# Will this change to a Trainium2 kernel pass its check?

The kernel runs 3 model parts in a row (pe, gru, lumina) on the 8 cores of one Trainium2 chip. It is written with Tile and Bass and kept as a source tree under src/, which a build step joins into one file. The check builds it, runs it in the instruction-level simulator with the race detector on, and compares the outputs with a reference. The source before the change passes.

## The change

~~~diff
--- a/src/gru/layer.py
+++ b/src/gru/layer.py
@@ -27,5 +27,5 @@
     steps.run(k, g, entry.spread, entry.last, between)
     tables.use(k, tables.ATTENTION)
     late = output.rows(k, g, 4, 2, 0, [(k.dve, g.mul_n[5])], sb.g_y1[:, 1])
-    return g, late, lambda: output.rows(k, g, 0, 4, 2, [(k.act, g.sig_z[5])], sb.g_y1[:, 0])
+    return g, late, lambda: output.rows(k, g, 0, 4, 3, [], sb.g_y1[:, 0])
 
--- a/src/gru/plan.py
+++ b/src/gru/plan.py
@@ -5,20 +5,20 @@
 ROWS = (
     ("g_w_in", W0, (P, 6, 2304), BF, "down", "gru"),
     ("g_w_back", W0 + 27648, (P, 6, 2304), BF, "down", "gru"),
-    ("g_w_o", W0 + 55296, (P, 6, 768), BF, "down", "gru_out"),
+    ("g_w_o", W0 + 55296, (P, 6, 768), BF, "down", "l_wo"),
     ("g_h", G0, (P, 2, 192), F32, "down", "gru"),
     ("g_hb", G0 + 1536, (P, 192), BF, "down", "gru"),
     ("g_hT", G0 + 1920, (P, 6, 7, 32), BF, "down", "gru_out"),
     ("g_xT", G0 + 4608, (P, 6, 6, 32), BF, "down", "gru_out"),
     ("g_b_in", G0 + 6912, (1, 2304), BF, "down", "gru"),
-    ("g_b_o", G0 + 11520, (1, 768), BF, "down", "gru_out"),
+    ("g_b_o", G0 + 11520, (1, 768), BF, "down", "l_wo"),
     ("g_r", A0 + 25856, (P, 192), F32, "gru", "gru"),
     ("g_z", A0 + 26624, (P, 192), F32, "gru", "gru"),
     ("g_xn", A0 + 34688, (P, 2, 192), F32, "gru", "gru"),
     ("g_u", A0 + 28160, (P, 192), F32, "gru", "gru"),
     ("g_t", A0 + 28928, (P, 192), F32, "gru", "gru"),
     ("g_n", A0 + 29696, (P, 192), F32, "gru", "gru"),
-    ("g_hC", A0 + 33536, (P, 6, 6, 16), BF, "gru", "gru_out"),
-    ("g_y1", A0 + 30464, (P, 2, 768), BF, "gru", "l_in"),
+    ("g_hC", A0 + 33536, (P, 6, 6, 16), BF, "gru", "l_wo"),
+    ("g_y1", A0 + 30464, (P, 2, 768), BF, "gru", "l_wo"),
 )
 
--- a/src/lumina/layer.py
+++ b/src/lumina/layer.py
@@ -1,7 +1,7 @@
 from src.common import tables
 from src.common.warm import warm
 from src.lumina import attention, enter, load, mlp, mod, output, project
-BANK_SPARE = 7
+BANK_SPARE = 2
 def prefetch_early(k):
     for key, out, in_ in load.projection_weights(k):
         k.stream.push(key, out, in_, [(k.pe, k.up_done[7])])
@@ -14,8 +14,7 @@
         self.batch, self.mark = enter.load_angles(k), None
     def make(self, k):
         self.mark = enter.tables(k, self.batch)
-def heads(k, angles):
-    ones = enter.blank(k)
+def heads(k, angles, ones):
     warm(k, BANK_SPARE, 8)
     h = enter.spread(k, mod.gains(k))
     turns, v = project.run(k, h, angles, ones)
--- a/src/lumina/mlp.py
+++ b/src/lumina/mlp.py
@@ -23,7 +23,7 @@
         k.dve.after(k.act, silu[j])
         hid[j] = k.dve.mark(nc.vector.tensor_mul(sb.l_hid[:, j], sb.l_sg[:, j % 2], up))
     return hid
-def run(k, x2_mark, sent):
+def run(k, x2_mark):
     nc, sb = k.nc, k.sb
     hid = hidden(k)
     k.stream.wait(k.pe, "l_down")
@@ -35,7 +35,7 @@
         for j in range(HC):
             k.pe.after(k.dve, hid[j])
             inst = nc.tensor.matmul(ps, lhsT=sb.l_w_down[:, j, m * P : (m + 1) * P], rhs=sb.l_hid[:, j], start=(j == 0), stop=(j == HC - 1))
-        spreads.append(reduce.spread(k, m, ps, k.pe.mark(inst), sent))
+        spreads.append(reduce.spread(k, m, ps, k.pe.mark(inst)))
     reduce.exchange(k, "ff", spreads, "h2")
     ff, mark = reduce.total(k, "ff", BANK_SUM, [])
     gate = mod.vector(k, GATE_M, 0, KC).unsqueeze(2).broadcast_to([P, KC, OWN])
--- a/src/lumina/output.py
+++ b/src/lumina/output.py
@@ -18,7 +18,7 @@
             k.pe.after(*spreads[m - 4])
         nc.tensor.matmul(ps, lhsT=sb.l_w_o[:, 0, cols], rhs=sb.l_mix[:, 0], start=True, stop=False)
         mark = k.pe.mark(nc.tensor.matmul(ps, lhsT=sb.l_w_o[0:64, 1, cols], rhs=sb.l_mix[0:64, 1], start=False, stop=True))
-        spreads.append(reduce.spread(k, m, ps, mark, 0))
+        spreads.append(reduce.spread(k, m, ps, mark))
     reduce.exchange(k, "att", spreads, "nall")
 def finish(k, x_mark):
     nc, sb = k.nc, k.sb
--- a/src/lumina/plan.py
+++ b/src/lumina/plan.py
@@ -58,12 +58,10 @@
     ("l_y", V0 + 29696, (P, 12, 32), BF, "l_down", "end"),
     ("l_yn", V0 + 30464, (32, 1536), BF, "l_down", "end"),
 )
-HEADS_USE = (
-    "k_mats", "k_eps", "k_minus", "v_cols", "l_mod", "l_g1", "l_g2", "l_nall", "l_hT", "l_cosT", "l_sinT",
-    "l_sq", "l_rs", "l_ln", "l_qg", "l_t1", "l_t2", "l_qa", "l_ka", "l_va", "l_PT", "l_lnr", "l_rl", "l_m2", "l_mix", "l_send", "l_recv", "l_w_qkv",
-    "l_w_o", "l_w_gate", "l_w_up", "l_w_down",
+MIDDLE_USE = (
+    "k_mats", "k_eps", "pe_y0", "g_w_o", "g_hC", "g_b_o", "g_y1", "l_mod", "l_g2", "l_recv", "l_x2", "l_xT", "l_x2b", "l_c", "l_sq2", "l_rstd",
+    "l_h2", "l_h2all",
 )
-MIDDLE_USE = ("k_mats", "k_eps", "l_mod", "l_g2", "l_recv", "l_x2", "l_xT", "l_x2b", "l_c", "l_sq2", "l_rstd", "l_h2", "l_h2all")
 TAIL_USE = (
     "k_mats", "l_mod", "l_recv", "l_x2", "l_h2all", "l_w_gate", "l_w_up", "l_w_down", "l_sg", "l_hid", "l_send", "l_c2", "l_y", "l_yn",
 )
--- a/src/lumina/reduce.py
+++ b/src/lumina/reduce.py
@@ -1,14 +1,14 @@
 from src.lumina.config import KC, OWN
-def spread(k, m, ps, mark, free):
+def spread(k, m, ps, mark):
     dst, src = k.sb.l_send[:, :, m], ps.rearrange("p (s t) -> p s t", t=OWN)
     line, copy = ((k.act, k.nc.scalar.copy), (k.dve, k.nc.vector.tensor_copy))[m % 2]
     line.after(k.pe, mark)
-    k.x.departed(line, free)
+    k.x.departed(line, k.send_free)
     return line, line.mark(copy(dst, src))
 def exchange(k, key, spreads, behind):
     for line, mark in spreads[-2:]:
         k.pool.after(line, mark)
-    k.x.scatter(key, k.sb.l_recv[:, :, :], k.sb.l_send[:, :, :, :].rearrange("p s m t -> p s (m t)"), (k.pool, behind))
+    k.send_free = k.x.scatter(key, k.sb.l_recv[:, :, :], k.sb.l_send[:, :, :, :].rearrange("p s m t -> p s (m t)"), (k.pool, behind))
 def total(k, key, bank, free):
     ps = k.sb.bank(bank)[:, 0 : KC * OWN]
     k.x.arrived(k.pe, key)
--- a/src/main.py
+++ b/src/main.py
@@ -16,7 +16,7 @@
         self.pe, self.act, self.dve = Line(tc, nc.tensor, "pe"), Line(tc, nc.scalar, "act"), Line(tc, nc.vector, "dve")
         self.pool, self.sp = Line(tc, nc.gpsimd, "pool"), Line(tc, nc.sync, "sp")
         self.stream, self.x = Stream(tc, self.sp), Exchange(tc, nc)
-        self.up_done = {}
+        self.up_done, self.send_free = {}, 0
         self.sb = Arena(tc.nc, [*consts.ROWS, *vectors.ROWS, *pe_plan.ROWS, *gru_plan.ROWS, *lumina_plan.ROWS])
         consts.name_matrices(self.sb)
 def input_shard_spec():
--- a/src/pe/plan.py
+++ b/src/pe/plan.py
@@ -40,7 +40,7 @@
     ("pe_h2", A0 + 15360, (P, 8, 160), BF, "wo", "up"),
     ("pe_rstd", A0 + 17920, (P, 2, 160), F32, "wo", "wo"),
     ("pe_hid", A0 + 29184, (P, 32, 160), BF, "up", "down"),
-    ("pe_y0", A0 + 19200, (P, 8, 160), BF, "down", "gru_out"),
+    ("pe_y0", A0 + 19200, (P, 8, 160), BF, "down", "l_wo"),
     ("pe_y0n", A0 + 21760, (P, 2, 1024), BF, "down", "gru_out"),
 )
 
--- a/src/schedule.py
+++ b/src/schedule.py
@@ -18,26 +18,26 @@
         angles = lumina.Angles(k)
         g, late, early = gru.run(k, entry)
         x = enter.norm_and_send(k, g, late)
+        ones = enter.blank(k)
         wide, narrow = mlp.rows(k, y)
+        k.pe.after(k.dve, narrow)
+        angles.make(k)
         k.x.arrived(k.pool, "nall")
         y0.send(k, 0, 128, sb.pe_y0n[:, 0], (k.act, wide))
         y0.send(k, 128, 32, sb.pe_y0n[0:32, 1], (k.dve, narrow))
+        lumina.prefetch_late(k)
+        lumina.heads(k, angles.mark, ones)
+        y0.arrived(k, k.sp)
+    with passage(k, "middle", plan.MIDDLE_USE, (y1,)):
         y1.send(k, 64, 32, sb.g_y1[0:32, 1], (k.act, late))
         y1.send(k, 0, 64, sb.g_y1[0:64, 0], (k.act, early()))
-        angles.make(k)
-    with passage(k, "heads", plan.HEADS_USE, (y0, y1)):
-        lumina.prefetch_late(k)
-        lumina.heads(k, angles.mark)
+        x2 = lumina.middle(k, x)
         y1.arrived(k, k.sp)
-        y0.arrived(k, k.sp)
-    y1.store(k, k.outs[1], 6, 0)
-    with passage(k, "middle", plan.MIDDLE_USE):
-        x2 = lumina.middle(k, x)
-        sent = k.x.sent
         k.x.arrived(k.sp, "h2")
     y0.store(k, k.outs[0], 10, 0)
+    y1.store(k, k.outs[1], 6, 0)
     with passage(k, "tail", plan.TAIL_USE, (y2,)):
-        rows = mlp_of_lumina.run(k, x2, sent)
+        rows = mlp_of_lumina.run(k, x2)
         y2.send(k, 0, 32, sb.l_yn[:, :], *rows)
         k.x.departed(k.pool, k.x.sent)
         y2.arrived(k, k.sp)
~~~

## Review

The diff moves y1 sends from the passage before heads into the middle passage, merges heads into that earlier passage, and lengthens lifetimes of pe_y0, g_w_o, g_hC, g_b_o and g_y1. The hunk in src/schedule.py is the start: which passages, use lists and exchange counts surround the moved calls in the old file?

~~~text
$ cat -n src/schedule.py | sed -n '1,60p'
1	from concourse import mybir
2	from src.common.results import Rows
3	from src.common.sections import passage, trunk
4	from src.gru import layer as gru
5	from src.lumina import enter, plan
6	from src.lumina import layer as lumina
7	from src.lumina import mlp as mlp_of_lumina
8	from src.pe import layer as pe
9	from src.pe import mlp
10	def run(k):
11	    with k.tc.manual_schedule(engines={mybir.EngineType.SP}):
12	        stages(k)
13	def stages(k):
14	    sb = k.sb
15	    y0, y1, y2 = Rows(k, "y0", 160, 1024), Rows(k, "y1", 96, 768), Rows(k, "y2", 32, 1536)
16	    with trunk(k, "trunk"):
17	        y, entry = pe.run(k)
18	        angles = lumina.Angles(k)
19	        g, late, early = gru.run(k, entry)
20	        x = enter.norm_and_send(k, g, late)
21	        wide, narrow = mlp.rows(k, y)
22	        k.x.arrived(k.pool, "nall")
23	        y0.send(k, 0, 128, sb.pe_y0n[:, 0], (k.act, wide))
24	        y0.send(k, 128, 32, sb.pe_y0n[0:32, 1], (k.dve, narrow))
25	        y1.send(k, 64, 32, sb.g_y1[0:32, 1], (k.act, late))
26	        y1.send(k, 0, 64, sb.g_y1[0:64, 0], (k.act, early()))
27	        angles.make(k)
28	    with passage(k, "heads", plan.HEADS_USE, (y0, y1)):
29	        lumina.prefetch_late(k)
30	        lumina.heads(k, angles.mark)
31	        y1.arrived(k, k.sp)
32	        y0.arrived(k, k.sp)
33	    y1.store(k, k.outs[1], 6, 0)
34	    with passage(k, "middle", plan.MIDDLE_USE):
35	        x2 = lumina.middle(k, x)
36	        sent = k.x.sent
37	        k.x.arrived(k.sp, "h2")
38	    y0.store(k, k.outs[0], 10, 0)
39	    with passage(k, "tail", plan.TAIL_USE, (y2,)):
40	        rows = mlp_of_lumina.run(k, x2, sent)
41	        y2.send(k, 0, 32, sb.l_yn[:, :], *rows)
42	        k.x.departed(k.pool, k.x.sent)
43	        y2.arrived(k, k.sp)
44	    y2.store(k, k.outs[2], 2, 0)
~~~

The old file runs trunk, heads, middle and tail; heads listed y0 and y1 as its fourth argument, and the change puts heads into trunk and gives y1 to middle. Imported in src/schedule.py lines 2 and 3: where are passage, trunk and Rows defined, and where are send and departed?

~~~text
$ grep -rnE 'def (passage|trunk|send|arrived|departed|scatter|store|push|wait|after|mark|bank|warm|rows|blank)\b|class ' src
src/main.py:11:class Kern:
src/pe/first.py:8:def blank(k):
src/pe/norm.py:5:class Norm:
src/pe/norm.py:16:def rows(k, s, t):
src/pe/layer.py:10:class Loads:
src/pe/mlp.py:50:def rows(k, y):
src/pe/project.py:29:class Chunks:
src/pe/attention.py:9:class State:
src/gru/output.py:3:def rows(k, g, first, steps, bank, free, out):
src/gru/layer.py:16:class Entry:
src/gru/steps.py:7:class Steps:
src/common/warm.py:1:def warm(k, bank, count):
src/common/arena.py:16:class Arena:
src/common/arena.py:31:    def bank(self, first, count=1):
src/common/sections.py:2:def trunk(k, name):
src/common/sections.py:5:def passage(k, name, uses, rows=()):
src/common/lines.py:1:class Line:
src/common/lines.py:7:    def mark(self, inst):
src/common/lines.py:15:    def after(self, line, value):
src/common/lines.py:19:class Batch:
src/common/stream.py:2:class Stream:
src/common/stream.py:8:    def push(self, key, out, in_, free=()):
src/common/stream.py:17:    def wait(self, line, key):
src/common/results.py:3:class Rows:
src/common/results.py:8:    def send(self, k, at, n, src, *ready):
src/common/results.py:14:    def arrived(self, k, line):
src/common/results.py:19:    def store(self, k, out, blocks, first):
src/common/rope.py:2:class Tables:
src/common/rope.py:25:class Turn:
src/common/exchange.py:1:class Exchange:
src/common/exchange.py:6:    def send(self, key, dst, src, behind=None, **pattern):
src/common/exchange.py:16:    def scatter(self, key, dst, src, behind=None):
src/common/exchange.py:18:    def arrived(self, line, key):
src/common/exchange.py:23:    def departed(self, line, sent):
src/common/softmax.py:2:class Pass:
src/build.py:43:class Module:
src/build.py:112:            self.edit(n.lineno, line.index(n.name.encode(), line.index(b"class " if isinstance(n, ast.ClassDef) else b"def ", n.col_offset) + 4), n.name, self.prefix + n.name)
src/lumina/layer.py:12:class Angles:
src/lumina/mod.py:31:def send(k, mark, past):
src/lumina/enter.py:47:def blank(k):
(41 lines in all)
~~~

Those lines placed passage and trunk in src/common/sections.py, departed in src/common/exchange.py, send in src/common/exchange.py and src/common/results.py, and rows at line 3 of src/gru/output.py. They did not show how use lists are treated. The diff moves the early rows to bank 3 with an empty wait list, so which banks, tiles and engines does rows use, and what waits remain?

~~~text
$ cat -n src/gru/output.py | sed -n '1,30p'
1	from src.common.names import P
2	from src.gru.config import FIRST_BLOCK, KC, SEQ, UNITS
3	def rows(k, g, first, steps, bank, free, out):
4	    nc, sb = k.nc, k.sb
5	    n, x0 = steps * SEQ, SEQ * (FIRST_BLOCK + first)
6	    ps = sb.bank(bank, 2)[0:n]
7	    for line, mark in free:
8	        k.pe.after(line, mark)
9	    k.pe.after(k.dve, g.compact[first + steps - 1])
10	    for i in range(8):
11	        k.stream.wait(k.pe, f"g_w_o{i}")
12	    for at, width in ((0, 512), (512, 256)):
13	        cols = slice(at, at + width)
14	        for c in range(KC):
15	            lhs = sb.g_hC[:, c, first : first + steps].rearrange("p s b -> p (s b)")
16	            nc.tensor.matmul(ps[:, cols], lhsT=lhs, rhs=sb.g_w_o[:, c, cols], start=(c == 0), stop=False)
17	        for c in range(at // P, (at + width) // P):
18	            nc.tensor.matmul(ps[:, c * P : (c + 1) * P], lhsT=sb.pe_y0[:, c, x0 : x0 + n], rhs=sb.k_ident[:, :], start=False, stop=False)
19	        inst = nc.tensor.matmul(ps[:, cols], lhsT=sb.k_ones[0:1, 0:n], rhs=sb.g_b_o[:, cols], start=False, stop=True)
20	    k.act.after(k.pe, k.pe.mark(inst))
21	    return k.act.mark(nc.scalar.copy(out[0:n], ps[:, 0:UNITS]))
~~~

Rows runs on banks 3 and 4 after the change, waits for the DVE mark compact[3] and g_w_o loads, reads g_hC, g_w_o, pe_y0 and g_b_o, and ACT copies out. Since these tiles now live until l_wo, what else does the plan hunk's file src/lumina/plan.py place in those bytes, and with which life names?

~~~text
$ cat -n src/lumina/plan.py | sed -n '1,72p'
1	from src.common.names import BF, F32, P
2	from src.pe.plan import A0
3	W0 = 68608
4	V0 = 4096
5	L0, L1 = A0, A0 + 29184 + 18048
6	ROWS = (
7	    ("l_w_qkv", W0, (P, 12, 576), BF, "down", "l_qkv"),
8	    ("l_w_o", W0 + 13824, (P, 2, 1536), BF, "down", "l_wo"),
9	    ("l_w_mod0", A0 + 29184, (P, 12, 640), BF, "wo", "wo"),
10	    ("l_w_mod3", A0 + 44544, (P, 12, 128), BF, "wo", "wo"),
11	    ("l_w_mod1", 4096, (P, 12, 256), BF, "att", "wo"),
12	    ("l_w_mod2", A0 + 20736, (P, 12, 128), BF, "wo", "wo"),
13	    ("l_w_gate", W0 + 47616, (P, 12, 512), BF, "gru", "l_ff"),
14	    ("l_w_up", W0 + 59904, (P, 12, 512), BF, "gru", "l_ff"),
15	    ("l_w_down", W0 + 72192, (P, 4, 1536), BF, "gru", "l_down"),
16	    ("l_silu", 3264, (P, 12), BF, "start", "wo"),
17	    ("l_modown", 3296, (P, 9), F32, "start", "gru"),
18	    ("l_mod", 3360, (P, 8, 9), F32, "start", "end"),
19	    ("l_g1", 3648, (P, 12), F32, "start", "end"),
20	    ("l_g2", 3712, (P, 12), F32, "start", "end"),
21	    ("l_th", 3776, (P, 12), F32, "start", "gru"),
22	    ("l_c0", 3872, (P, 12), F32, "start", "gru"),
23	    ("l_n", L0, (P, 768), BF, "l_in", "l_in"),
24	    ("l_nT", L0 + 1536, (P, 6, 32), BF, "l_in", "l_in"),
25	    ("l_nall", L0 + 7680, (P, 8, 6, 32), BF, "up", "l_in"),
26	    ("l_xT", L1, (P, 6, 32), BF, "l_in", "l_wo"),
27	    ("l_angx", W0 + 84480, (P, 8, 2, 32, 2), BF, "gru", "l_in"),
28	    ("l_angn", W0 + 86528, (P, 2, 2, 32), BF, "gru", "l_in"),
29	    ("l_cosT", W0 + 86784, (P, 256), BF, "gru", "l_qkv"),
30	    ("l_sinT", W0 + 87296, (P, 256), BF, "gru", "l_qkv"),
31	    ("l_recv", V0, (P, 8, 384), BF, "l_in", "l_down"),
32	    ("l_h2all", V0 + 6144, (P, 8, 12, 32), BF, "l_in", "l_ff"),
33	    ("l_hT", V0 + 12288, (P, 12, 256), BF, "l_in", "l_qkv"),
34	    ("l_sq", V0 + 18432, (P, 3, 256), BF, "l_qkv", "l_qkv"),
35	    ("l_rs", V0 + 19968, (P, 3, 256), F32, "l_qkv", "l_qkv"),
36	    ("l_ln", V0 + 23040, (P, 3, 256), F32, "l_qkv", "l_qkv"),
37	    ("l_qg", V0 + 26112, (P, 3, 256), BF, "l_qkv", "l_qkv"),
38	    ("l_t1", V0 + 27648, (P, 3, 256), BF, "l_qkv", "l_qkv"),
39	    ("l_t2", V0 + 29184, (P, 3, 256), BF, "l_qkv", "l_qkv"),
40	    ("l_qa", V0 + 30720, (P, 3, 256), BF, "l_in", "l_att"),
41	    ("l_ka", V0 + 32256, (P, 3, 256), BF, "l_in", "l_att"),
42	    ("l_va", V0 + 33792, (P, 2, 3, 128), BF, "l_in", "l_att"),
43	    ("l_PT", V0 + 35328, (P, 3, 2, 256), BF, "l_att", "l_att"),
44	    ("l_lnr", V0 + 38400, (P, 2, 256), F32, "l_att", "l_att"),
45	    ("l_rl", V0 + 40448, (P, 2, 256), F32, "l_att", "l_att"),
46	    ("l_m2", V0 + 42496, (P, 6), BF, "l_att", "l_att"),
47	    ("l_mix", V0 + 42528, (P, 2, 256), BF, "l_att", "l_wo"),
48	    ("l_send", V0 + 43552, (P, 8, 12, 32), BF, "l_wo", "l_down"),
49	    ("l_x2", V0 + 18432, (P, 12, 32), F32, "l_wo", "l_down"),
50	    ("l_x2b", V0 + 19968, (P, 12, 32), BF, "l_wo", "l_wo"),
51	    ("l_c", V0 + 20736, (P, 12, 32), F32, "l_wo", "l_wo"),
52	    ("l_sq2", V0 + 22272, (P, 12, 32), BF, "l_wo", "l_wo"),
53	    ("l_rstd", V0 + 23040, (P, 2, 32), F32, "l_wo", "l_wo"),
54	    ("l_h2", V0 + 23296, (P, 12, 32), BF, "l_wo", "l_wo"),
55	    ("l_hid", V0 + 24064, (P, 4, 256), BF, "l_ff", "l_down"),
56	    ("l_sg", V0 + 26112, (P, 2, 256), F32, "l_ff", "l_ff"),
57	    ("l_c2", V0 + 28160, (P, 12, 32), F32, "l_down", "l_down"),
58	    ("l_y", V0 + 29696, (P, 12, 32), BF, "l_down", "end"),
59	    ("l_yn", V0 + 30464, (32, 1536), BF, "l_down", "end"),
60	)
61	HEADS_USE = (
62	    "k_mats", "k_eps", "k_minus", "v_cols", "l_mod", "l_g1", "l_g2", "l_nall", "l_hT", "l_cosT", "l_sinT",
63	    "l_sq", "l_rs", "l_ln", "l_qg", "l_t1", "l_t2", "l_qa", "l_ka", "l_va", "l_PT", "l_lnr", "l_rl", "l_m2", "l_mix", "l_send", "l_recv", "l_w_qkv",
64	    "l_w_o", "l_w_gate", "l_w_up", "l_w_down",
65	)
66	MIDDLE_USE = ("k_mats", "k_eps", "l_mod", "l_g2", "l_recv", "l_x2", "l_xT", "l_x2b", "l_c", "l_sq2", "l_rstd", "l_h2", "l_h2all")
67	TAIL_USE = (
68	    "k_mats", "l_mod", "l_recv", "l_x2", "l_h2all", "l_w_gate", "l_w_up", "l_w_down", "l_sg", "l_hid", "l_send", "l_c2", "l_y", "l_yn",
69	)
~~~

In src/lumina/plan.py l_w_gate runs from W0+47616 with 12288 bytes and l_w_up from W0+59904, with W0 68608; g_w_o begins at the W0+55296 of its own file. Is the GRU's W0 the same number, and where is A0?

~~~text
$ grep -rnE '^(A0|W0|G0|V0|L0|[A-Z0, ]+) = |import .*[AGW]0|g_w_o|l_w_(gate|up|down)|stream\.push|up_done' src
src/main.py:10:EIGHT = ("core_a", "core_b", "hbm")
src/main.py:19:        self.up_done = {}
src/pe/first.py:4:PRODUCTS = {5: 0, 9: 1, 11: 2}
src/pe/first.py:5:ANGLES = {6: 0, 8: 1, 10: 2}
src/pe/first.py:6:ROTATE = {9: 0, 11: 1, 13: 2}
src/pe/first.py:7:IDLE = {2: 10, 3: 3, 4: 3, 5: 3, 10: 2}
src/pe/config.py:2:TOKENS, WIDTH, HIDDEN = 1280, 1024, 4096
src/pe/config.py:3:KC = WIDTH // P
src/pe/config.py:4:HEAD = 64
src/pe/config.py:5:TILES = TOKENS // P
src/pe/config.py:6:OWN = TOKENS // CORES
src/pe/config.py:7:SLOTS = 16
src/pe/config.py:8:EPS = 1e-5
src/pe/config.py:9:SCALE = 0.125
src/pe/config.py:10:CHUNKS = ((0, 4, 0, 512, 64, 0), (4, 4, 512, 512, 64, 64), (8, 2, 1024, 256, 32, 128))
src/pe/output.py:4:BANKS = (0, 1, 2, 3)
src/pe/layer.py:30:        k.stream.push(key, out, in_)
src/pe/layer.py:35:        k.stream.push(key, out, in_, [(k.dve, k.norms.rows[TILES - 1])])
src/pe/layer.py:37:        k.stream.push(key, out, in_, [(k.pe, projected.last)])
src/pe/layer.py:46:        k.stream.push(key, out, in_, [free])
src/pe/layer.py:48:    k.stream.push(*mod_loads[3], [(k.dve, x_mark)])
src/pe/mlp.py:5:HC = HIDDEN // P
src/pe/mlp.py:6:BANKS = (0, 1, 2, 3, 6, 7, 4, 5)
src/pe/mlp.py:24:            k.up_done[j // 4] = k.pe.n
src/pe/plan.py:5:ROWS = (
src/pe/attention.py:4:PIECES = ((0, 640), (640, 640))
src/pe/attention.py:6:JOBS = [(j, h) for j in range(len(CHUNKS)) for h in range(2)]
src/pe/attention.py:7:LEAD = 1
src/pe/attention.py:8:LATER = (1, 3)
src/gru/config.py:1:STEPS, SEQ, UNITS = 6, 16, 768
src/gru/config.py:2:GROUPS, EACH = 4, 192
src/gru/config.py:3:KC = 6
src/gru/output.py:11:        k.stream.wait(k.pe, f"g_w_o{i}")
src/gru/output.py:16:            nc.tensor.matmul(ps[:, cols], lhsT=lhs, rhs=sb.g_w_o[:, c, cols], start=(c == 0), stop=False)
src/gru/layer.py:6:    up = k.up_done
src/gru/layer.py:9:            k.stream.push(key, out, in_, [(k.pe, mark)])
src/gru/plan.py:2:from src.pe.plan import A0
src/gru/plan.py:3:W0 = 4096
src/gru/plan.py:4:G0 = A0 + 29184 + 10240
src/gru/plan.py:5:ROWS = (
(92 lines in all)
~~~

The grep showed W0 = 4096 in src/gru/plan.py line 3, so g_w_o covers bytes 59392 to 68608, below the lumina W0 and above the end of l_send at 53792; A0 was not shown. The early rows on banks 3 and 4 have an empty wait list, and the output hunk's loop comes just before; which banks does src/lumina/output.py use, and who reads them?

~~~text
$ cat -n src/lumina/output.py | sed -n '1,60p'
1	from src.common import norm
2	from src.common.names import ALU, P
3	from src.common.warm import warm
4	from src.lumina import mod, reduce
5	from src.lumina.config import GATE_A, KC, OWN, SHIFT_M, TOKENS, WIDTH, XC
6	BANKS, BANK_SUM, BANKS_NORM, BANK_SPARE = (0, 1, 2, 6), 7, (3, 4), 5
7	def partials(k, mixed):
8	    nc, sb = k.nc, k.sb
9	    spreads = []
10	    for h in range(3):
11	        k.pe.after(k.dve, mixed[h])
12	    for i in range(2):
13	        k.stream.wait(k.pe, f"l_w_o{i}")
14	    for m in range(KC):
15	        ps = sb.bank(BANKS[m % 4])[:, 0:TOKENS]
16	        cols = slice(m * P, (m + 1) * P)
17	        if m >= 4:
18	            k.pe.after(*spreads[m - 4])
19	        nc.tensor.matmul(ps, lhsT=sb.l_w_o[:, 0, cols], rhs=sb.l_mix[:, 0], start=True, stop=False)
20	        mark = k.pe.mark(nc.tensor.matmul(ps, lhsT=sb.l_w_o[0:64, 1, cols], rhs=sb.l_mix[0:64, 1], start=False, stop=True))
21	        spreads.append(reduce.spread(k, m, ps, mark, 0))
22	    reduce.exchange(k, "att", spreads, "nall")
23	def finish(k, x_mark):
24	    nc, sb = k.nc, k.sb
25	    warm(k, BANK_SPARE, 20)
26	    att, mark = reduce.total(k, "att", BANK_SUM, [])
27	    gate = mod.vector(k, GATE_A, 0, KC).unsqueeze(2).broadcast_to([P, KC, OWN])
28	    k.dve.after(k.pe, mark)
29	    k.dve.chain(nc.vector.tensor_mul(sb.l_x2[:, :, :], att, gate))
30	    twice = sb.l_xT[:, :, :].rearrange("p c t -> p (c t)").unsqueeze(1).broadcast_to([P, 2, XC * OWN])
31	    x2 = sb.l_x2[:, :, :].rearrange("p (two c) t -> p two (c t)", two=2)
32	    k.dve.after(k.act, x_mark)
33	    k.dve.mark(nc.vector.tensor_tensor(out=sb.l_x2b[:, :, :].rearrange("p (two c) t -> p two (c t)", two=2), in0=x2, in1=twice, op=ALU.add))
34	    x2_mark = k.dve.mark(nc.vector.tensor_tensor(out=x2, in0=x2, in1=twice, op=ALU.add))
35	    h2 = norm.short_norm(
36	        k, x2_mark, sb.l_x2[:, :, :], sb.l_x2b[:, :, :], sb.l_c[:, :, :], sb.l_sq2[:, :, :], sb.l_rstd[:, 1], sb.l_rstd[:, 0], KC, OWN, WIDTH,
37	        sb.k_eps[:, 1:2], BANKS_NORM, sb.l_h2[:, :, :], sb.l_g2[:, :], mod.vector(k, SHIFT_M, 0, KC), lambda i: warm(k, BANK_SPARE, (3, 5)[i]),
38	    )
39	    k.pool.after(k.dve, h2)
40	    k.x.gather("h2", sb.l_h2all[:, :, :, :].rearrange("p r c t -> p r (c t)"), sb.l_h2[:, :, :].rearrange("p c t -> p (c t)"), (k.pool, "att"))
41	    warm(k, BANK_SPARE, 16)
42	    return x2_mark
~~~

In src/lumina/output.py partials uses banks 0, 1, 2, 6, while finish sums in bank 7 and hands banks 3 and 4 to short_norm, the same banks that the early rows fill and ACT then reads. The call is at line 35. On which mark does PE write these banks in src/common/norm.py, and does it come after the ACT copy?

~~~text
$ cat -n src/common/norm.py | sed -n '1,60p'
1	from src.common.names import ACT, ALU, P
2	def affine(k, line, out, x, scale, shift):
3	    if line is k.act:
4	        return line.mark(k.nc.scalar.activation(out=out, in_=x, func=ACT.Identity, scale=scale, bias=shift))
5	    return line.mark(k.nc.vector.tensor_scalar(out=out, in0=x, scalar1=scale, scalar2=shift, op0=ALU.mult, op1=ALU.add))
6	def sums(k, parts, bank, n):
7	    ps = k.sb.bank(bank)[:, 0:n]
8	    for i, (part, line, mark) in enumerate(parts):
9	        k.pe.after(line, mark)
10	        inst = k.nc.tensor.matmul(ps, lhsT=k.sb.k_ones[:, :], rhs=part, start=(i == 0), stop=(i == len(parts) - 1))
11	    return k.pe.mark(inst)
12	def root(k, bank, n, mark, width, eps, ln, rstd):
13	    nc = k.nc
14	    k.act.after(k.pe, mark)
15	    m = k.act.mark(nc.scalar.activation(out=ln, in_=k.sb.bank(bank)[:, 0:n], func=ACT.Ln, scale=1.0 / width, bias=eps))
16	    k.act.after(k.act, m)
17	    m = k.act.mark(nc.scalar.activation(out=rstd, in_=ln, func=ACT.Exp, scale=-0.5))
18	    return m
19	def feature_norm(k, x, x_mark, parts, c, sq, ln, rstd, chunks, n, width, eps, banks, out, gain, bias, idle=None):
20	    nc, sb = k.nc, k.sb
21	    total = sums(k, parts, banks[0], n)
22	    mean = sb.bank(banks[0])[:, 0:n].unsqueeze(1).broadcast_to([P, chunks, n])
23	    k.dve.after(k.pe, total)
24	    k.dve.after(k.dve, x_mark)
25	    centred = k.dve.mark(nc.vector.scalar_tensor_tensor(out=c, in0=mean, scalar=-1.0 / width, in1=x, op0=ALU.mult, op1=ALU.add))
26	    if idle:
27	        idle(0)
28	    k.act.after(k.dve, centred)
29	    half = chunks // 2
30	    squares = []
31	    for a, b in ((0, half), (half, chunks)):
32	        m = k.act.mark(nc.scalar.activation(out=sq[:, a:b], in_=c[:, a:b], func=ACT.Square))
33	        squares += [(sq[:, i], k.act, m) for i in range(a, b)]
34	    total = sums(k, squares, banks[1], n)
35	    if idle:
36	        idle(1)
37	    m = root(k, banks[1], n, total, width, eps, ln, rstd)
38	    k.dve.after(k.act, m)
39	    k.dve.after(k.dve, centred)
40	    m = k.dve.chain(nc.vector.tensor_mul(c, c, rstd.unsqueeze(1).broadcast_to([P, chunks, n])))
41	    k.act.after(k.dve, m)
42	    marks = [(line, affine(k, line, out[:, i], c[:, i], gain(i), bias(i))) for i, line in ((i, (k.dve, k.act)[i % 2]) for i in range(chunks))]
43	    return marks[-2:]
44	def short_norm(k, x_mark, x, xb, c, sq, ln, rstd, chunks, n, width, eps, banks, out, gain, bias, idle):
45	    nc, sb = k.nc, k.sb
46	    wide = lambda column: column.unsqueeze(2).broadcast_to([P, chunks, n])
47	    row = lambda ap: ap.unsqueeze(1).broadcast_to([P, chunks, n])
48	    total = sums(k, [(xb[:, i], k.dve, x_mark - 1) for i in range(chunks)], banks[0], n)
49	    idle(0)
50	    k.dve.after(k.pe, total)
51	    k.dve.after(k.dve, x_mark)
52	    centred = k.dve.chain(nc.vector.scalar_tensor_tensor(out=c, in0=row(sb.bank(banks[0])[:, 0:n]), scalar=-1.0 / width, in1=x, op0=ALU.mult, op1=ALU.add))
53	    k.act.after(k.dve, centred)
54	    squared = k.act.mark(nc.scalar.activation(out=sq, in_=c, func=ACT.Square))
55	    total = sums(k, [(sq[:, i], k.act, squared) for i in range(chunks)], banks[1], n)
56	    idle(1)
57	    m = root(k, banks[1], n, total, width, eps, ln, rstd)
58	    k.dve.after(k.act, squared)
59	    k.dve.chain(nc.vector.tensor_mul(c, c, wide(gain)))
60	    k.dve.after(k.act, m)
~~~

Yes for banks, no for order: short_norm lines 48 and 55 write bank 3 after DVE mark x2_mark - 1 and bank 4 after the ACT mark squared; ACT is in line behind the copy for bank 4, but bank 3 shows no such wait. Hazard one is that write. The others are bank 2 in warm, send_free, the moved ones and the lives. What do heads and middle in src/lumina/layer.py add?

~~~text
$ cat -n src/lumina/layer.py | sed -n '1,40p'
1	from src.common import tables
2	from src.common.warm import warm
3	from src.lumina import attention, enter, load, mlp, mod, output, project
4	BANK_SPARE = 7
5	def prefetch_early(k):
6	    for key, out, in_ in load.projection_weights(k):
7	        k.stream.push(key, out, in_, [(k.pe, k.up_done[7])])
8	def prefetch_late(k):
9	    k.x.arrived(k.sp, "nall")
10	    for key, out, in_ in load.mlp_weights(k):
11	        k.stream.push(key, out, in_, [(k.pe, k.down_done)])
12	class Angles:
13	    def __init__(self, k):
14	        self.batch, self.mark = enter.load_angles(k), None
15	    def make(self, k):
16	        self.mark = enter.tables(k, self.batch)
17	def heads(k, angles):
18	    ones = enter.blank(k)
19	    warm(k, BANK_SPARE, 8)
20	    h = enter.spread(k, mod.gains(k))
21	    turns, v = project.run(k, h, angles, ones)
22	    return output.partials(k, attention.run(k, turns, v))
23	def middle(k, x):
24	    x2 = output.finish(k, x)
25	    tables.use(k, tables.SILU)
26	    return x2
~~~

With the banks of rows and short_norm overlapping, the wait that could order ACT's copy with PE's write to bank 3 depends on what after and mark do on a Line, the class that the grep placed in src/common/lines.py. Does after wait on a count per engine pair, and does mark carry anything further?

~~~text
$ cat -n src/common/lines.py | sed -n '1,40p'
1	class Line:
2	    def __init__(self, tc, engine, name):
3	        self.e, self.name = engine, name
4	        self.sem = tc.alloc_semaphore(f"line_{name}")
5	        self.n = 0
6	        self.seen = {}
7	    def mark(self, inst):
8	        inst.then_inc(self.sem, 1)
9	        self.n += 1
10	        return self.n
11	    def chain(self, inst):
12	        value = self.mark(inst)
13	        self.after(self, value)
14	        return value
15	    def after(self, line, value):
16	        if value and self.seen.get(line.name, 0) < value:
17	            self.e.wait_ge(line.sem, value)
18	            self.seen[line.name] = value
19	class Batch:
20	    def __init__(self, tc, name):
21	        self.name, self.sem, self.n = name, tc.alloc_semaphore(f"batch_{name}"), 0
22	    def load(self, engine, out, in_):
23	        engine.dma_start(out=out, in_=in_).then_inc(self.sem, 16)
24	        self.n += 16
25	        return self
26	    def done(self, line):
27	        if line.seen.get(self.name, 0) < self.n:
28	            line.e.wait_ge(self.sem, self.n)
29	            line.seen[self.name] = self.n
~~~

In layer.py middle calls finish at once, and after waits on one engine's count and skips a value already seen; mark only increments. So x_mark, made before the early rows, does not cover their copy. The schedule hunk encloses both in one passage; does src/common/sections.py add any order inside a passage, or for the y0 rows now in trunk?

~~~text
$ cat -n src/common/sections.py | sed -n '1,40p'
1	from contextlib import contextmanager
2	def trunk(k, name):
3	    return k.tc.tile_critical(name=name)
4	@contextmanager
5	def passage(k, name, uses, rows=()):
6	    fin = k.tc.alloc_semaphore(f"fin_{name}")
7	    lines = (k.pe, k.act, k.dve, k.pool, k.sp)
8	    done = {(fin, len(lines)): k.sb.whole(uses)}
9	    done |= {(r.got, 1): [r.buf[:, :, :]] for r in rows}
10	    with k.tc.tile_critical(name=name, done=done):
11	        yield
12	        for line in lines:
13	            line.after(line, line.n)
14	            line.e.nop().then_inc(fin, 1)
~~~

The lines add no order inside a passage: each engine waits for itself at the end, then increments fin; done also binds each listed row buffer to its got semaphore. Trunk has no done of its own there, and y0 moves to it; what orders y0.store behind it is not in these lines. In Rows of src/common/results.py, who sends, who increments got and who waits?

~~~text
$ cat -n src/common/results.py | sed -n '1,30p'
1	from src.common.names import BF, CORES
2	RUN = 2048
3	class Rows:
4	    def __init__(self, k, name, rows, width):
5	        self.name, self.pieces = name, []
6	        self.buf = k.nc.dram_tensor(f"rows_{name}", [CORES, rows, width], BF)
7	        self.got = k.tc.alloc_semaphore(f"got_{name}")
8	    def send(self, k, at, n, src, *ready):
9	        key = f"{self.name}_{at}"
10	        for line, mark in ready:
11	            k.pool.after(line, mark)
12	        k.x.send(key, self.buf[:, at : at + n, :], src, repeat="R p f -> S R p f")
13	        self.pieces.append(key)
14	    def arrived(self, k, line):
15	        for key in self.pieces:
16	            k.x.arrived(line, key)
17	        line.e.clobber_nop([line.e.lower_ap(self.buf[:, :, :])])
18	        line.e.nop().then_inc(self.got, 1)
19	    def store(self, k, out, blocks, first):
20	        n = CORES * 16
21	        dst = out[first * n : (first + blocks) * n, :].rearrange("(i c b) d -> i c (b d)", c=CORES, b=16)
22	        src = self.buf[:, 16 * first : 16 * (first + blocks), :].rearrange("c (i b) d -> i c (b d)", b=16)
23	        for i in range(blocks):
24	            k.nc.sync.dma_start(out=dst[i], in_=src[i], cond=k.pid < 1, max_dma_last_dim=RUN)
~~~

The lines put y1.send's wait for early() on Pool; arrived gives the row buffer to its caller's engine, so y0's end in trunk rests on Tile's own bookkeeping, which was not seen. Between the early rows and bank 3, finish also calls total from the diff's src/lumina/reduce.py. Does total make PE wait for a later ACT mark?

~~~text
$ grep -rnE . src/lumina/reduce.py
1:from src.lumina.config import KC, OWN
2:def spread(k, m, ps, mark, free):
3:    dst, src = k.sb.l_send[:, :, m], ps.rearrange("p (s t) -> p s t", t=OWN)
4:    line, copy = ((k.act, k.nc.scalar.copy), (k.dve, k.nc.vector.tensor_copy))[m % 2]
5:    line.after(k.pe, mark)
6:    k.x.departed(line, free)
7:    return line, line.mark(copy(dst, src))
8:def exchange(k, key, spreads, behind):
9:    for line, mark in spreads[-2:]:
10:        k.pool.after(line, mark)
11:    k.x.scatter(key, k.sb.l_recv[:, :, :], k.sb.l_send[:, :, :, :].rearrange("p s m t -> p s (m t)"), (k.pool, behind))
12:def total(k, key, bank, free):
13:    ps = k.sb.bank(bank)[:, 0 : KC * OWN]
14:    k.x.arrived(k.pe, key)
15:    for line, mark in free:
16:        k.pe.after(line, mark)
17:    for r in range(8):
18:        inst = k.nc.tensor.matmul(ps, lhsT=k.sb.k_ident[:, :], rhs=k.sb.l_recv[:, r], start=(r == 0), stop=(r == 7))
19:    return ps.rearrange("p (m t) -> p m t", t=OWN), k.pe.mark(inst)
~~~

No: total at src/lumina/reduce.py lines 14 to 18 waits for arrivals, and finish passes an empty free list, so PE gains no ACT wait. On the printed lines ACT's copy of bank 3 is unordered with PE's write in sums. Exchange, A0, and y0 at the end of trunk stay open. Does the run report that bank 3 conflict?

## Verdict

1. The change calls early() in middle before finish and moves its product to banks 3 and 4 with an empty wait list; src/gru/output.py line 21 makes ACT copy both banks to g_y1.
2. Before, the early rows used banks 2 and 3 in trunk, and the passage heads lay between them and finish. Now both share one passage, and src/common/sections.py lines 12 to 14 synchronise only at its end.
3. src/lumina/output.py lines 6 and 35 to 37 give banks 3 and 4 to short_norm. For bank 3, PE waits for DVE mark x2_mark - 1 (norm.py line 48). DVE's wait at output.py line 32 is for x_mark, made before early(); total's free list is empty, and y1.send makes Pool wait, not PE. No printed line orders ACT's copy before PE's write to bank 3.
4. Bank 4 is closed: PE waits for squared (lines 54 and 55), an ACT mark later than the copy.
5. Lives: g_w_o covers 59392 to 68608, above l_send's end 53792 and below the lumina W0. Tiles at A0 offsets against the lumina weights stay open, because A0 was not printed.
6. Also open: send_free and scatter's return, y0 without done in trunk, warm on bank 2, and earlier readers of banks 3 and 4. They weigh less than step 3, which fires on printed lines: a data race on bank 3.

Forecast: data race.

## The check

~~~text
tile_stack_pe_gru_lumina.py: 44 modules, 1727 lines
E   concourse.bass_interp.WorkerRaceCondition: Worker process crashed during simulation: 3 (exit code 1), 4 (exit code 1), 5 (exit code 1), 6 (exit code 1), 7 (exit code 1)
E   Worker 3 raised bass_rust.PsumBankConflict: PSUM bank conflict (core 2): PE WRITE(psum_banks) and the earlier Activation READ(psum_banks) both use PSUM bank 3, partitions 0-31, and nothing orders them: the earlier instruction is Activation instruction #227 and engine PE is only synchronized with Activation instructions through #226. Two engines may not access one 2048-byte PSUM bank within the same 32-partition quadrant at the same time, reads included and whether or not their bytes overlap (here partitions 0-63 on Activation and 0-127 on PE): the bank is one single-ported RAM per partition and the hardware does not arbitrate. On trn2 the NEFF runs to completion and NRT reports TRAINIUM_NC_ERROR_TYPE_PSUM_COLLISION (NRT_EXEC_COMPLETED_WITH_ERR, code 1004), a colliding read can return corrupted data and a colliding Activation or DVE write is mostly dropped; measured for every pairing of a PE write, an Activation read or write and a DVE read or write in one block, clean across quadrants and across banks. Order the two with a semaphore wait, or put them on different banks. (neuron-c
E   Prior Instruction I-3842 : ACT TensorCopy wait:S[line_pe]>=333 out=[dt.bfloat16@timed_kernel/g_y1_171_set:[[1536, 64], [1, 768]]] in=[dt.float32@psum_banks_set+1536:[[4096, 64], [1, 768]]]  update:S[line_act]++1 layer=timed_kernel
E   Current Instruction I-3880 :  PE Matmult wait:S[line_dve]>=227 out=[dt.float32@psum_banks_set+1536:[[4096, 128], [1, 32]]] in=[dt.bfloat16@timed_kernel/l_x2b_215_set:[[384, 128], [1, 32]], dt.bfloat16@timed_kernel/k_mats_101_set+384:[[512, 128], [1, 128]]] start_tensor_calc=True stop_tensor_calc=False tile_size=(128, 128) tile_position=(0, 0)  layer=timed_kernel
E   Prior READ AP: PhysicalAccessPattern(ap=[[4096, 64], [1, 768]], offset=1536, dtype=dt.float32, dynamic_ap_info=None, memref='psum_banks', memsetref='psum_banks_set', shape_register=None, bass_ap=None)
E   Current WRITE AP: PhysicalAccessPattern(ap=[[4096, 128], [1, 32]], offset=1536, dtype=dt.float32, dynamic_ap_info=None, memref='psum_banks', memsetref='psum_banks_set', shape_register=None, bass_ap=None)
E   Prior Instruction Traceback:
E     File "test_sim_stack_pe_gru_lumina.py", line 1161, in test_tile_stack_pe_gru_lumina
E       _rtest()
E     File "test_sim_stack_pe_gru_lumina.py", line 867, in test_tile_stack_pe_gru_lumina
E       _ret = tile_stack_pe_gru_lumina_kernel(tc, ins, outs)
E     File "src/main.py:35, in tile_stack_pe_gru_lumina_kernel
E       schedule__run(k)
E     File "src/schedule.py:12, in schedule__run
E       schedule__stages(k)
E     File "src/schedule.py:33, in schedule__stages
E       y1.send(k, 0, 64, sb.g_y1[0:64, 0], (k.act, early()))
E     File "src/gru/layer.py:30, in <lambda>
E       return g, late, lambda: gru_output__rows(k, g, 0, 4, 3, [], sb.g_y1[:, 0])
E     File "src/gru/output.py:21, in gru_output__rows
E       return k.act.mark(nc.scalar.copy(out[0:n], ps[:, 0:gru_config__UNITS]))
E   Current Instruction Traceback:
E     File "test_sim_stack_pe_gru_lumina.py", line 1161, in test_tile_stack_pe_gru_lumina
E       _rtest()
E     File "test_sim_stack_pe_gru_lumina.py", line 867, in test_tile_stack_pe_gru_lumina
E       _ret = tile_stack_pe_gru_lumina_kernel(tc, ins, outs)
E     File "src/main.py:35, in tile_stack_pe_gru_lumina_kernel
E       schedule__run(k)
E     File "src/schedule.py:12, in schedule__run
E       schedule__stages(k)
E     File "src/schedule.py:34, in schedule__stages
E       x2 = lumina_layer__middle(k, x)
E     File "src/lumina/layer.py:23, in lumina_layer__middle
E       x2 = lumina_output__finish(k, x)
E     File "src/lumina/output.py:35, in lumina_output__finish
E       h2 = common_norm__short_norm(
E     File "src/common/norm.py:48, in common_norm__short_norm
E       total = common_norm__sums(k, [(xb[:, i], k.dve, x_mark - 1) for i in range(chunks)], banks[0], n)
E     File "src/common/norm.py:10, in common_norm__sums
E       inst = k.nc.tensor.matmul(ps, lhsT=k.sb.k_ones[:, :], rhs=part, start=(i == 0), stop=(i == len(parts) - 1))
E   (The other workers' errors are in this exception's `raised`, and on stderr.)
1 failed
~~~

## Finding the cause

Yes: the run reports a PSUM bank 3 conflict on core 2, ACT's TensorCopy into g_y1 against PE's Matmult in sums, PE being synchronised with ACT only through #226 while the copy is #227. Workers 4 to 7 also crashed. Do the other entries of check.log name the same bank and the same two instructions?

~~~text
$ grep -rnE 'PsumBankConflict|only synchronized|SemaphoreRace|RaceCondition|uninitialized|potentially conflicting|deadlock' check.log
330:E   concourse.bass_interp.WorkerRaceCondition: Worker process crashed during simulation: 3 (exit code 1), 4 (exit code 1), 5 (exit code 1), 6 (exit code 1), 7 (exit code 1)
331:E   Worker 3 raised bass_rust.PsumBankConflict: PSUM bank conflict (core 2): PE WRITE(psum_banks) and the earlier Activation READ(psum_banks) both use PSUM bank 3, partitions 0-31, and nothing orders them: the earlier instruction is Activation instruction #227 and engine PE is only synchronized with Activation inst
~~~

The listing shows lines 330 and 331: workers 3 to 7 crashed, and worker 3's message names bank 3; what the other workers raised is not printed here. Finish's line 32 makes DVE wait for an ACT mark x_mark before the tensor that PE awaits. Which mark does norm_and_send in src/lumina/enter.py return for it?

~~~text
$ cat -n src/lumina/enter.py | sed -n '1,60p'
1	from src.common import consts, norm, rope
2	from src.common.lines import Batch
3	from src.common.names import ALU, P
4	from src.lumina import load, mod
5	from src.lumina.config import EPS, KC, SHIFT_A, XC
6	BANK_X, BANK_N, BANK_ANGLES = 5, 6, 7
7	def turn(k, rows, mark, bank, out, copier):
8	    ps = k.sb.bank_bf(bank)[:, 0 : XC * 32]
9	    k.pe.after(*mark)
10	    for c in range(XC):
11	        inst = k.nc.tensor.transpose(ps[:, c * 32 : (c + 1) * 32], rows[:, c * P : (c + 1) * P], k.sb.k_ident[0:32, 0:32])
12	    copier.after(k.pe, k.pe.mark(inst))
13	    copy = k.nc.scalar.copy if copier is k.act else k.nc.vector.tensor_copy
14	    return copier.mark(copy(out.rearrange("p c t -> p (c t)"), ps))
15	def norm_and_send(k, g, rows_mark):
16	    nc, sb = k.nc, k.sb
17	    y = sb.g_y1[0:32, 1]
18	    k.dve.after(k.act, rows_mark)
19	    for i in range(2):
20	        inst = nc.vector.bn_stats(sb.v_st[0:32, 0, i], y[:, 384 * i : 384 * i + 384])
21	    k.dve.chain(inst)
22	    stats = k.dve.mark(nc.vector.bn_aggr(sb.v_mv[0:32, 0], sb.v_st[0:32, 0].rearrange("p a b -> p (a b)")))
23	    rs = sb.v_rs[0:32, 0:1]
24	    k.pool.after(k.dve, stats)
25	    k.pool.chain(nc.gpsimd.tensor_scalar_add(rs, sb.v_mv[0:32, 0, 1:2], EPS))
26	    root = k.pool.mark(consts.inverse_root(k, rs, 1, 32))
27	    k.dve.after(k.pool, root)
28	    k.dve.after(k.dve, stats)
29	    n = k.dve.mark(nc.vector.tensor_scalar(out=sb.l_n[0:32, :], in0=y, scalar1=sb.v_mv[0:32, 0, 0:1], scalar2=rs, op0=ALU.subtract, op1=ALU.mult))
30	    k.pe.after(k.act, g.heads[6])
31	    k.pe.after(k.dve, g.tails[6])
32	    x = turn(k, y, (k.act, rows_mark), BANK_X, sb.l_xT[:, :, :], k.act)
33	    k.pool.after(k.dve, turn(k, sb.l_n[0:32, :], (k.dve, n), BANK_N, sb.l_nT[:, :, :], k.dve))
34	    k.x.gather("nall", sb.l_nall[:, :, :, :].rearrange("p r c t -> p r (c t)"), sb.l_nT[:, :, :].rearrange("p c t -> p (c t)"), (k.pool, "mod"))
35	    return x
36	def load_angles(k):
37	    batch = Batch(k.tc, "l_angles")
38	    k.pool.after(k.pe, k.down_done)
39	    load.angles(k, batch)
40	    return batch
41	def tables(k, batch):
42	    sb = k.sb
43	    batch.done(k.pool)
44	    angles = rope.Tables(sb.l_angx, BANK_ANGLES)
45	    angles.add(k, [(sb.l_angn[:, i], out[:, :].rearrange("p (c s b) -> p s c b", s=2, b=16)) for i, out in enumerate((sb.l_cosT, sb.l_sinT))])
46	    return angles.copied
47	def blank(k):
48	    nc, sb = k.nc, k.sb
49	    nc.vector.memset(sb.l_qa[64:128, :, :], 0.0)
50	    nc.vector.memset(sb.l_ka[64:128, :, :], 1.0)
51	    return k.dve.mark(nc.vector.memset(sb.l_va[:, :, :, :], 1.0))
52	def spread(k, gains):
53	    sb, marks = k.sb, []
54	    k.act.after(k.dve, gains)
55	    k.dve.after(k.dve, gains)
56	    for line in (k.dve, k.act):
57	        k.x.arrived(line, "nall")
58	    for c in range(KC):
59	        dst = sb.l_hT[:, c].rearrange("p (r t) -> p r t", t=32)
60	        line = (k.dve, k.act)[c % 2]
~~~

The lines show that x is the ACT mark of the turn copy in trunk (enter.py lines 14, 32 and 35), taken before early() adds ACT's copy, so DVE's wait at line 32 of finish stops short of it. Does a DVE wait on the copy's own mark, ahead of finish, carry through to PE's write on bank 3?

The message names ACT's TensorCopy from PSUM bank 3 into g_y1 (src/gru/output.py line 21) and PE's later Matmult on bank 3 (src/common/norm.py line 10, called from line 48), with PE ordered only through ACT #226 while the copy is #227. The change moves early() to banks 3 and 4 and into the middle passage, just before finish, whose short_norm takes BANKS_NORM (3, 4). PE waits there for DVE mark x2_mark - 1; DVE had waited for ACT mark x, made in trunk before the copy, and reduce.total adds no ACT wait. The hunk in src/schedule.py puts early() beside finish; bank 3 was among the early rows' banks before the change too. A DVE wait on the copy's mark before finish reaches PE through the mark that PE already awaits.

~~~diff
--- a/src/schedule.py
+++ b/src/schedule.py
@@ -30,7 +30,9 @@
         y0.arrived(k, k.sp)
     with passage(k, "middle", plan.MIDDLE_USE, (y1,)):
         y1.send(k, 64, 32, sb.g_y1[0:32, 1], (k.act, late))
-        y1.send(k, 0, 64, sb.g_y1[0:64, 0], (k.act, early()))
+        copied = early()
+        y1.send(k, 0, 64, sb.g_y1[0:64, 0], (k.act, copied))
+        k.dve.after(k.act, copied)
         x2 = lumina.middle(k, x)
         y1.arrived(k, k.sp)
         k.x.arrived(k.sp, "h2")
~~~

The bank 3 conflict should vanish, because PE's wait on DVE then includes ACT's copy, and the kernel should likely pass. The least certain part is the rest of the run after that point.

~~~text
tile_stack_pe_gru_lumina.py: 44 modules, 1729 lines
E   concourse.bass_interp.WorkerRaceCondition: Worker process crashed during simulation: 1 (exit code 1), 2 (exit code 1), 3 (exit code 1), 4 (exit code 1), 5 (exit code 1), 6 (exit code 1), 7 (exit code 1), 8 (exit code 1)
E   Worker 1 raised bass_rust.SemaphoreRace: Activation (I-4119) waits for semaphore $112 exchange_left >= 128, which can be met by Pool (I-3448) (incremented it to 80), Pool (I-3488) (incremented it to 96), Pool (I-3490) (incremented it to 112), Pool (I-3813) (incremented it to 128) and also by Pool (I-3813) (incremented it to 128), Pool (I-3820) (incremented it to 144), Pool (I-3844) (incremented it to 160), Pool (I-3933) (incremented it to 176): on hardware the wait may pass after either.
E   (The other workers' errors are in this exception's `raised`, and on stderr.)
1 failed
~~~

The bank conflict is gone; the run now names a semaphore race: ACT waits for exchange_left >= 128, which different Pool sends can meet because I-3820, I-3844 and I-3933 also increment it. The change's send_free feeds departed in src/lumina/reduce.py. In src/common/exchange.py, what does scatter return, and who counts exchange_left?

~~~text
$ cat -n src/common/exchange.py | sed -n '1,40p'
1	class Exchange:
2	    def __init__(self, tc, nc):
3	        self.tc, self.nc = tc, nc
4	        self.left, self.sent = tc.alloc_semaphore("exchange_left"), 0
5	        self.came = {}
6	    def send(self, key, dst, src, behind=None, **pattern):
7	        if behind:
8	            self.arrived(*behind)
9	        sem = self.tc.alloc_semaphore(f"came_{key}")
10	        self.nc.gpsimd.remote_dma_broadcast_einops(dst, src, sem, self.left, **pattern)
11	        self.sent += self.nc.gpsimd.remote_dma_broadcast_local_sem_inc
12	        self.came[key] = (sem, 16)
13	        return self.sent
14	    def gather(self, key, dst, src, behind=None):
15	        return self.send(key, dst, src, behind, repeat="R p f -> S p R f")
16	    def scatter(self, key, dst, src, behind=None):
17	        return self.send(key, dst, src, behind, rearrange="R p S f -> S p R f")
18	    def arrived(self, line, key):
19	        sem, value = self.came[key]
20	        if line.seen.get(key, 0) < value:
21	            line.e.wait_ge(sem, value)
22	            line.seen[key] = value
23	    def departed(self, line, sent):
24	        if line.seen.get("left", 0) < sent:
25	            line.e.wait_ge(self.left, sent)
26	            line.seen["left"] = sent
~~~

Exchange.send returns the running total sent, and each send raises one shared exchange_left, so att's total of 128 is ambiguous once the y1 sends and h2 follow before the tail's spread. The old schedule.py line 36 took sent after finish. Which callers of departed, sends and readers of send_free could a total taken there touch?

~~~text
$ grep -rnE 'departed\(|send_free|x\.sent|x\.(send|gather|scatter)\(|\.send\(k,' src
src/main.py:19:        self.up_done, self.send_free = {}, 0
src/pe/layer.py:59:    act, x2_mark = mlp.up(k, h2, (mod.BANK, mod.send(k, k.mod, h2)))
src/pe/layer.py:62:        k.x.departed(line, k.x.sent)
src/pe/attention.py:60:        k.x.scatter(f"mix{j}", sb.pe_mixall[:, :, own : own + each], sb.pe_mix[:, :, own : own + each])
src/schedule.py:26:        y0.send(k, 0, 128, sb.pe_y0n[:, 0], (k.act, wide))
src/schedule.py:27:        y0.send(k, 128, 32, sb.pe_y0n[0:32, 1], (k.dve, narrow))
src/schedule.py:32:        y1.send(k, 64, 32, sb.g_y1[0:32, 1], (k.act, late))
src/schedule.py:34:        y1.send(k, 0, 64, sb.g_y1[0:64, 0], (k.act, copied))
src/schedule.py:43:        y2.send(k, 0, 32, sb.l_yn[:, :], *rows)
src/schedule.py:44:        k.x.departed(k.pool, k.x.sent)
src/common/results.py:12:        k.x.send(key, self.buf[:, at : at + n, :], src, repeat="R p f -> S R p f")
src/common/exchange.py:23:    def departed(self, line, sent):
src/lumina/reduce.py:6:    k.x.departed(line, k.send_free)
src/lumina/reduce.py:11:    k.send_free = k.x.scatter(key, k.sb.l_recv[:, :, :], k.sb.l_send[:, :, :, :].rearrange("p s m t -> p s (m t)"), (k.pool, behind))
src/lumina/output.py:40:    k.x.gather("h2", sb.l_h2all[:, :, :, :].rearrange("p r c t -> p r (c t)"), sb.l_h2[:, :, :].rearrange("p c t -> p (c t)"), (k.pool, "att"))
src/lumina/mod.py:37:    k.x.gather("mod", sb.l_mod[:, :, :], sb.l_modown[:, :])
src/lumina/enter.py:34:    k.x.gather("nall", sb.l_nall[:, :, :, :].rearrange("p r c t -> p r (c t)"), sb.l_nT[:, :, :].rearrange("p c t -> p (c t)"), (k.pool, "mod"))
~~~

The grep showed that departed has three callers, and that reduce.spread at line 6 is the reader of send_free, set to 0 at src/main.py line 19 and to the scatter's returned total at reduce.py line 11, which is att's own total when the tail starts. In program order y2.send and ff come after the tail's first waits. Does a total of all sends, taken after finish, leave the tail's wait a single meaning?

The message names ACT's wait for exchange_left >= 128, which Pool sends I-3820, I-3844 and I-3933 can help to meet besides I-3813. The sends share the one semaphore left (src/common/exchange.py lines 4 and 10), and departed waits on its total. The change replaced sent, taken after finish, with send_free, the value returned by att's scatter (src/lumina/reduce.py line 11). Before the tail's spread waits at line 6, two y1 sends and the h2 gather have been issued too, so 128 can be reached without att's own increment of exchange_left. The total of all sends after finish, 176 in the message, can be met when every one of them has left.

~~~diff
--- a/src/schedule.py
+++ b/src/schedule.py
@@ -34,6 +34,7 @@
         y1.send(k, 0, 64, sb.g_y1[0:64, 0], (k.act, copied))
         k.dve.after(k.act, copied)
         x2 = lumina.middle(k, x)
+        k.send_free = k.x.sent
         y1.arrived(k, k.sp)
         k.x.arrived(k.sp, "h2")
     y0.store(k, k.outs[0], 10, 0)
~~~

The tail's ACT and DVE spreads should wait for 176 instead of 128, so the semaphore race should vanish and the kernel should likely pass. What comes after those waits, the ff exchange and the y2 send, is the part least certain from the lines read.

~~~text
tile_stack_pe_gru_lumina.py: 44 modules, 1730 lines
Relative error of output 0 in the simulator: 2.944e-03
Relative error of output 1 in the simulator: 3.911e-03
Relative error of output 2 in the simulator: 4.379e-03
1 passed
~~~

The fix was run again with one part left out at a time (lines of the changed kernel):
- src/schedule.py:33: needed; without it: E   concourse.bass_interp.WorkerRaceCondition: Worker process crashed during simulation: 1 (exit code 1), 3 (exit code 1), 5 (exit code 1), 6 (exit code 1), 7 (exit code 1), 8 (exit code 1)
- src/schedule.py:35: needed; without it: E   concourse.bass_interp.WorkerRaceCondition: Worker process crashed during simulation: 1 (exit code 1), 2 (exit code 1), 3 (exit code 1), 4 (exit code 1), 5 (exit code 1), 6 (exit code 1), 7 (exit c

## Why

The change fails in two places. In the middle passage early() makes ACT copy PSUM banks 3 and 4 to g_y1, and short_norm then has PE write bank 3 with nothing ordering that write after the copy; the first run reported PsumBankConflict on bank 3. With a DVE wait on the copy, the second run reported SemaphoreRace: ACT waited for exchange_left >= 128, att's total in send_free, while three later sends (y1 twice, h2) raise the same semaphore. With both fixes the check passed; leaving out either one brought back WorkerRaceCondition.

The first try slipped in expecting a likely pass from the bank 3 fix alone: send_free still held att's total.

In these runs the tail's wait on exchange_left held with the total of all sends issued before the tail and failed with att's earlier total.

Read before the verdict: src/schedule.py:1-60, src/gru/output.py:1-30, src/lumina/plan.py:1-72, src/lumina/output.py:1-60, src/common/norm.py:1-60, src/lumina/layer.py:1-40, src/common/lines.py:1-40, src/common/sections.py:1-40, src/common/results.py:1-30.
